# Will this change to a Trainium2 kernel pass its check?

The kernel runs 4 model parts in a row (lintf, samvit, mingru, tinystar) on the 8 cores of one Trainium2 chip. It is written with Tile and Bass and kept as a source tree under src/, which a build step joins into one file. The check builds it, runs it in the instruction-level simulator with the race detector on, and compares the outputs with a reference. The source before the change passes.

## The change

~~~diff
--- a/src/common/stream.py
+++ b/src/common/stream.py
@@ -1,5 +1,8 @@
+from src.common.isa import F32
 from src.common.lanes import Mark
-RING = 24
+RING = 32
+IN_FLIGHT = 1_100_000
+LARGE = 60_000
 class Batch:
     def __init__(self, name, loads, queue="sync"):
         self.name, self.loads, self.queue = name, loads, queue
@@ -10,7 +13,7 @@
         self.order, self.issued = [], 0
         self.begin()
     def begin(self):
-        self.count, self.live, self.done = [0] * RING, {}, []
+        self.count, self.live, self.done, self.flying = [0] * RING, {}, [], []
     def add(self, batches):
         self.order += batches
     def add_first(self, batches):
@@ -26,21 +29,36 @@
         if mark is not None:
             self.nc.sync.wait_ge(mark.sem, mark.count)
     def issue(self, batch):
+        large = size_of(batch.loads[0][0]) >= LARGE
+        groups = [[load] for load in batch.loads] if large else [batch.loads]
+        self.live[batch.name] = [self.load(group, getattr(self.nc, batch.queue)) for group in groups]
+    def load(self, loads, engine):
         slot = self.issued % RING
         self.issued += 1
-        engine = getattr(self.nc, batch.queue)
         if self.count[slot]:
             engine.wait_ge(self.ring[slot], self.count[slot])
-        for dst, src in batch.loads:
+        self.count[slot] += 16 * len(loads)
+        mark = Mark(self.ring[slot], self.count[slot])
+        if engine is self.nc.sync:
+            self.make_room(sum(size_of(dst) for dst, _ in loads), mark)
+        for dst, src in loads:
             engine.dma_start(out=dst, in_=src).then_inc(self.ring[slot], 16)
-        self.count[slot] += 16 * len(batch.loads)
-        mark = self.live[batch.name] = Mark(self.ring[slot], self.count[slot])
-        self.done += [(mark, dst) for dst, _ in batch.loads]
+        self.done += [(mark, dst) for dst, _ in loads]
         return mark
+    def make_room(self, size, mark):
+        while self.flying and sum(n for n, _ in self.flying) + size > IN_FLIGHT:
+            _, oldest = self.flying.pop(0)
+            self.nc.sync.wait_ge(oldest.sem, oldest.count)
+        self.flying.append((size, mark))
     def mark(self, *names):
         return [self.live.get(n) for n in names]
     def finish(self, done):
         for mark, ap in self.done:
             t = ap.tensor
             done.setdefault((mark.sem, mark.count), []).append(t[tuple(slice(None) for _ in t.shape)])
+def size_of(ap):
+    n = 4 if ap.dtype == F32 else 2
+    for k in ap.shape:
+        n *= k
+    return n
 
--- a/src/common/vectors.py
+++ b/src/common/vectors.py
@@ -9,6 +9,8 @@
     if joined:
         return [src[0:512, :].rearrange("(p k) n -> p k n", k=4), src[512:768, :].rearrange("(p k) n -> p k n", k=2)]
     return src.rearrange("(p k) n -> p k n", p=128)
+def pieces(tile, src, first, last, step):
+    return [(tile[:, k : k + step, :], src[:, k : k + step, :]) for k in range(first, last, step)]
 def wide_loads(vectors, stack):
     return [(stack[i : i + 1, : v.shape[0]], v.rearrange("(a n) -> a n", a=1)) for i, v in enumerate(vectors)]
 def tall_loads(vectors, stack):
--- a/src/lintf/loads.py
+++ b/src/lintf/loads.py
@@ -1,5 +1,5 @@
 from src.common.stream import Batch
-from src.common.vectors import tall_loads, tiled, wide_loads
+from src.common.vectors import pieces, tall_loads, tiled, wide_loads
 from src.lintf import config as C
 def batches(p):
     i, t = (lambda n: p.ins["lintf_" + n]), p.t
@@ -18,6 +18,6 @@
     ups = [Batch(f"l.up{k}", [(t("l.up")[:, k, :], up[:, k, :])]) for k in range(4)]
     vec = wide_loads([i(n) for n in C.WIDE_M], t("l.wide_m")) + tall_loads([i("b_mup")], t("l.tall"))
     out += [ups[0], Batch("l.vec", vec), Batch("l.rows2", rows[3:]), *ups[1:]]
-    out += [Batch(f"l.down{c}", [(t("l.down")[:, 8 * c : 8 * c + 8, :], down[:, 8 * c : 8 * c + 8, :])]) for c in range(2)]
+    out += [Batch(f"l.down{c}", pieces(t("l.down"), down, 8 * c, 8 * c + 8, 4)) for c in range(2)]
     return out
 
--- a/src/mingru/loads.py
+++ b/src/mingru/loads.py
@@ -1,9 +1,10 @@
 from src.common.stream import Batch
-from src.common.vectors import tall_loads, tiled
+from src.common.vectors import pieces, tall_loads, tiled
 from src.mingru import config as C
 def batches(p):
     i, t = (lambda n: p.ins["mingru_" + n]), p.t
-    plain = lambda name, src: Batch("m." + name, [(t("m." + name), i(src).rearrange("(k p) n -> p k n", p=128))])
+    plain = lambda name, src: Batch("m." + name, pieces(t("m." + name), i(src).rearrange("(k p) n -> p k n", p=128), 0, i(src).shape[0] // 128, 4))
+    split = lambda name, src: Batch("m." + name, pieces(t("m." + name), tiled(i(src)), 0, 4, 1))
     w = lambda name, src: Batch("m." + name, [(t("m." + name), tiled(i(src)))])
     row = lambda n: i(n).rearrange("(a n) -> a n", a=1)
     small = Batch("m.vec", tall_loads([i("b_u"), i("b_f")], t("m.vec")) + [
@@ -12,5 +13,5 @@
         (t("m.gm"), row("g_m").to_broadcast([C.ROWS, C.WIDTH])),
     ])
     own = [small, w("wf", "w_f"), w("wu", "w_u"), w("wy", "w_y"), plain("wo", "w_o")]
-    return own, [w("gate", "w_mgate"), w("up", "w_mup"), plain("down", "w_mdown")]
+    return own, [split("gate", "w_mgate"), split("up", "w_mup"), plain("down", "w_mdown")]
 
--- a/src/samvit/loads.py
+++ b/src/samvit/loads.py
@@ -1,6 +1,6 @@
 from concourse import bass
 from src.common.stream import Batch
-from src.common.vectors import tall_loads, tiled, wide_loads
+from src.common.vectors import pieces, tall_loads, tiled, wide_loads
 from src.samvit import config as C
 def batches(p, core):
     i, t = (lambda n: p.ins["samvit_" + n]), p.t
@@ -18,9 +18,9 @@
         w("wv", "w_v"),
         Batch("s.own", [(t("s.own"), pick(half))]),
         Batch("s.far", [(t("s.far"), pick(1 - half))]),
-        *[Batch(f"s.up{c}", [(t("s.up")[:, 2 * c : 2 * c + 2, :], up[:, 2 * c : 2 * c + 2, :])]) for c in range(3)],
+        *[Batch(f"s.up{c}", pieces(t("s.up"), up, 2 * c, 2 * c + 2, 1)) for c in range(3)],
     ]
     return first, [
-        *[Batch(f"s.down{c}", [(t("s.down")[:, 6 * c : 6 * c + 6, :], down[:, 6 * c : 6 * c + 6, :])]) for c in range(2)],
+        *[Batch(f"s.down{c}", pieces(t("s.down"), down, 6 * c, 6 * c + 6, 2)) for c in range(2)],
     ]
 
~~~

## Review

The change makes the stream keep a list of marks per batch and throttle the sync queue by bytes in flight. Which lines of src/common/stream.py define live, mark, wait and the order in which batches are issued before the change?

~~~text
$ cat -n src/common/stream.py | sed -n '1,60p'
1	from src.common.lanes import Mark
2	RING = 24
3	class Batch:
4	    def __init__(self, name, loads, queue="sync"):
5	        self.name, self.loads, self.queue = name, loads, queue
6	class Stream:
7	    def __init__(self, program):
8	        self.nc = program.nc
9	        self.ring = [program.tc.alloc_semaphore(f"load{i}") for i in range(RING)]
10	        self.order, self.issued = [], 0
11	        self.begin()
12	    def begin(self):
13	        self.count, self.live, self.done = [0] * RING, {}, []
14	    def add(self, batches):
15	        self.order += batches
16	    def add_first(self, batches):
17	        self.order[:0] = batches
18	    def through(self, name, after=None):
19	        self.hold(after)
20	        while True:
21	            batch = self.order.pop(0)
22	            self.issue(batch)
23	            if batch.name == name:
24	                return
25	    def hold(self, mark):
26	        if mark is not None:
27	            self.nc.sync.wait_ge(mark.sem, mark.count)
28	    def issue(self, batch):
29	        slot = self.issued % RING
30	        self.issued += 1
31	        engine = getattr(self.nc, batch.queue)
32	        if self.count[slot]:
33	            engine.wait_ge(self.ring[slot], self.count[slot])
34	        for dst, src in batch.loads:
35	            engine.dma_start(out=dst, in_=src).then_inc(self.ring[slot], 16)
36	        self.count[slot] += 16 * len(batch.loads)
37	        mark = self.live[batch.name] = Mark(self.ring[slot], self.count[slot])
38	        self.done += [(mark, dst) for dst, _ in batch.loads]
39	        return mark
40	    def mark(self, *names):
41	        return [self.live.get(n) for n in names]
42	    def finish(self, done):
43	        for mark, ap in self.done:
44	            t = ap.tensor
45	            done.setdefault((mark.sem, mark.count), []).append(t[tuple(slice(None) for _ in t.shape)])
~~~

Lines 28 to 41 show that live holds one Mark and that issue returns it; after the change live holds a list, mark returns a list of lists, and issue returns None. Hazards: callers of mark or issue meeting a list; a ring slot reused by another queue; sync blocking in make_room; exhausted semaphores. Who uses the stream's methods?

~~~text
$ grep -rnE '\.mark\(|\.issue\(|\.live|\.through\(|\.hold\(|stream|Stream|\.begin\(|\.finish\(' src
src/tinystar/query.py:11:    columns(p, t("t.cols"), parts, 3, p.stream.mark("t.vec"), p.act)
src/tinystar/query.py:14:    pool.after(p.stream.mark("t.vec")).tensor_copy(t("t.sel"), t("t.pick"))
src/tinystar/query.py:39:    p.stream.through("t.down", after=hT)
src/tinystar/query.py:81:    p.bank[bank].free = p.dve.after(m, p.stream.mark("t.vn")).tensor_copy(dst, src)
src/tinystar/mlp.py:12:    m = turned_product(p, p.bank[1], t("t.wo"), [(k, t("t.mT")[:, k, :]) for k in range(6)], B, 6, [mT, p.stream.mark("t.wo")], onto=True)
src/tinystar/mlp.py:28:    hid = up_gelu(p, t("t.hid"), x, t("t.up"), t("t.cols"), C.BIAS_UP, (0, 1, 2), h2s.there, [p.stream.mark("t.up")] * 3, per_bank=1)
src/tinystar/mlp.py:31:        steps = [(t("t.sel"), t("t.x1")[:, C.COLS[c]]), bias_row(p, t("t.eighth"), C.ROW_DOWN, C.COLS[c], C.TOTAL)] + [(t("t.hid")[:, j, :], t("t.down")[:, j, C.COLS[c]], hid[j], p.stream.mark("t.down")) for j in range(3)]
src/tinystar/loads.py:3:from src.common.stream import Batch
src/tinystar/attend.py:41:            lane = p.pe.after(m, p.stream.mark("t.vn"), v if j == 5 else None, p.bank[MIX].free)
src/samvit/mlp.py:23:        x1 = chain(p, out, [(other[:, k, :], t("s.far")[:, k, C.COLS[c]]) for k in range(3)], [heads.there, p.stream.mark("s.far")], part="next")
src/samvit/mlp.py:46:    p.stream.through("t.kn", after=h2[0])
src/samvit/mlp.py:47:    hid = up_gelu(p, t("s.hid"), t("s.h2T"), t("s.up"), t("s.cols"), C.BIAS_UP, (0, 1, 6, 7), h2, [p.stream.mark("s.up0", "s.up1", "s.up2")] * 3)
src/samvit/mlp.py:50:        steps += [(t("s.hid")[:, j, :], t("s.down")[:, j, C.COLS[c]], hid[j], p.stream.mark(f"s.down{j // 6}")) for j in range(12)]
src/samvit/loads.py:2:from src.common.stream import Batch
src/samvit/attend.py:13:    columns(p, p.t("s.cols"), parts, 1, p.stream.mark("s.vec"), p.act)
src/samvit/attend.py:50:    p.stream.through("s.up2", after=hT[0])
src/schedule.py:32:    p.stream.add_first(first[:2] + m_own[:1] + [vec])
src/schedule.py:34:        p.stream.add(batches)
src/schedule.py:39:    p.dve.after(p.stream.mark("t.vec")).tensor_scalar(p.t("t.eighth"), p.t("t.rows")[0:2, :], 0.125, None, ALU.mult)
src/schedule.py:44:        p.stream.add(l_loads.batches(p))
src/schedule.py:48:            p.stream.through("l.up0")
src/schedule.py:51:            p.stream.through("t.vec")
src/schedule.py:56:            p.stream.through("l.down1", after=states.here)
src/schedule.py:60:            p.stream.through("s.far", after=rows.here)
src/schedule.py:67:            p.stream.through("s.down1", after=heads.here)
src/schedule.py:71:            p.stream.through("m.gate", after=halves.here)
src/schedule.py:76:            p.stream.through("m.up", after=pieces.here)
src/schedule.py:81:            p.stream.through("m.down", after=trail.here)
src/schedule.py:88:            p.stream.through("t.vn")
src/schedule.py:95:            p.stream.hold(h2s.here)
src/common/stream.py:6:class Stream:
src/common/stream.py:11:        self.begin()
src/common/stream.py:13:        self.count, self.live, self.done = [0] * RING, {}, []
src/common/stream.py:19:        self.hold(after)
src/common/stream.py:22:            self.issue(batch)
src/common/stream.py:37:        mark = self.live[batch.name] = Mark(self.ring[slot], self.count[slot])
src/common/stream.py:41:        return [self.live.get(n) for n in names]
src/common/lanes.py:9:        return lambda *args, **how: self.lane.issue(op, False, args, how)
src/common/lanes.py:14:        self.begin()
src/common/lanes.py:38:        return lambda *args, **how: self.issue(op, True, args, how)
(64 lines in all)
~~~

The list shows callers of mark across several files, with the first 40 of 64 matches printed. The order of batches is set in src/schedule.py. Which batches are queued in which order, and with which holds?

~~~text
$ cat -n src/schedule.py | sed -n '1,80p'
1	from contextlib import ExitStack
2	from src.common import consts, exchange, outputs, slots, warm
3	from src.common.isa import ALU, FN
4	from src.common.program import Program
5	from src.lintf import attend as l_attend
6	from src.lintf import loads as l_loads
7	from src.lintf import mix as l_mix
8	from src.lintf import mlp as l_mlp
9	from src.lintf import plan as l_plan
10	from src.mingru import loads as m_loads
11	from src.mingru import mlp as m_mlp
12	from src.mingru import plan as m_plan
13	from src.mingru import scan as m_scan
14	from src.mingru import windows as m_windows
15	from src.samvit import attend as s_attend
16	from src.samvit import loads as s_loads
17	from src.samvit import mlp as s_mlp
18	from src.samvit import plan as s_plan
19	from src.samvit import scores as s_scores
20	from src.tinystar import attend as t_attend
21	from src.tinystar import keys as t_keys
22	from src.tinystar import loads as t_loads
23	from src.tinystar import mlp as t_mlp
24	from src.tinystar import plan as t_plan
25	from src.tinystar import query as t_query
26	from src.tinystar import total as t_total
27	PLAN = [*consts.PLAN, *slots.PLAN, *l_plan.PLAN, *s_plan.PLAN, *m_plan.PLAN, *t_plan.PLAN]
28	def fill(p, core):
29	    first, second = s_loads.batches(p, core)
30	    m_own, m_late = m_loads.batches(p)
31	    vec, kn, vn, t_first, t_late = t_loads.batches(p, core)
32	    p.stream.add_first(first[:2] + m_own[:1] + [vec])
33	    for batches in (first[2:], second, m_own[1:], [kn], m_late, t_first, [vn], t_late):
34	        p.stream.add(batches)
35	def ahead(p):
36	    s_attend.ahead(p)
37	    m_scan.ahead(p)
38	    t_query.ahead(p)
39	    p.dve.after(p.stream.mark("t.vec")).tensor_scalar(p.t("t.eighth"), p.t("t.rows")[0:2, :], 0.125, None, ALU.mult)
40	def run(tc, ins, outs):
41	    with ExitStack() as stack, tc.manual_schedule():
42	        p = Program(tc, ins, outs, PLAN, stack)
43	        t, nc = p.t, p.nc
44	        p.stream.add(l_loads.batches(p))
45	        side = nc.vector.snap(nc.vector.partition_id() // 4)
46	        p.gathered = slots.gathered(p)
47	        with p.section("lintf"):
48	            p.stream.through("l.up0")
49	            core = nc.sync.partition_id()
50	            fill(p, core)
51	            p.stream.through("t.vec")
52	            consts.make(p)
53	            nc.gpsimd.remote_dma_hostgen_rebase()
54	            k, mine = l_attend.stage(p)
55	            states = exchange.gather(p, "states", t("l.states"), t("l.mine").rearrange("p j f -> p (j f)"), mine)
56	            p.stream.through("l.down1", after=states.here)
57	            y = l_mlp.stage(p, l_mix.stage(p, k, states, ahead))
58	            warm.spin(p, 0, 10)
59	            rows = exchange.swap(p, "rows", t("l.pair")[:, 0, :], t("l.pair")[:, 1, :], y)
60	            p.stream.through("s.far", after=rows.here)
61	        with p.section("samvit"):
62	            s_attend.prepare(p)
63	            qk, v = s_attend.stage(p, side)
64	            m_windows.prepare(p)
65	            mT = s_scores.stage(p, qk, v)
66	            heads = exchange.swap(p, "heads", t("s.other"), t("s.mT").rearrange("p j r -> p (j r)"), mT)
67	            p.stream.through("s.down1", after=heads.here)
68	            s_mlp.early(p, mT)
69	            part = s_mlp.stage(p, heads)
70	            halves = exchange.scatter(p, "halves", t("s.halves"), t("s.part"), part, "R (m S j) c -> S (R m j) c", m=4, j=4)
71	            p.stream.through("m.gate", after=halves.here)
72	        with p.section("mingru"):
73	            p.act.engine.preload_act_table(FN.Silu)
74	            piece, y1 = m_windows.stage(p, None)
75	            pieces = exchange.gather(p, "pieces", t("m.pieces"), t("m.piece").rearrange("p k r -> p (k r)"), piece)
76	            p.stream.through("m.up", after=pieces.here)
77	            t_keys.turn(p, range(0, 12), (4, 5, 6, 7), t_keys.double(p))
78	            warm.spin(p, 1, 7)
79	            g = m_scan.stage(p, pieces)
80	            trail = exchange.scatter(p, "trail", t("m.gT"), t("m.g"), g)
~~~

The earlier list pointed at src/common/lanes.py. How does its after handle nested lists of marks and None, and how does it remember which counts were already met?

~~~text
$ cat -n src/common/lanes.py | sed -n '1,80p'
1	EPOCH = [0]
2	class Mark:
3	    def __init__(self, sem, count):
4	        self.sem, self.count, self.epoch = sem, count, EPOCH[0]
5	class Quiet:
6	    def __init__(self, lane):
7	        self.lane = lane
8	    def __getattr__(self, op):
9	        return lambda *args, **how: self.lane.issue(op, False, args, how)
10	class Lane:
11	    def __init__(self, name, engine, sem):
12	        self.name, self.engine, self.sem = name, engine, sem
13	        self.quiet = Quiet(self)
14	        self.begin()
15	    def begin(self):
16	        self.count, self.covered, self.seen, self.touched = 0, True, {}, {}
17	    def after(self, *marks):
18	        for m in marks:
19	            if isinstance(m, (list, tuple)):
20	                self.after(*m)
21	            elif m is not None and m.epoch == EPOCH[0] and self.seen.get(id(m.sem), 0) < m.count:
22	                self.engine.wait_ge(m.sem, m.count)
23	                self.seen[id(m.sem)] = m.count
24	        return self
25	    def issue(self, op, marked, args, how):
26	        for a in (*args, *how.values()):
27	            tensor = getattr(a, "tensor", None)
28	            if tensor is not None and tensor.name not in self.touched:
29	                self.touched[tensor.name] = a
30	        inst = getattr(self.engine, op)(*args, **how)
31	        self.covered = marked
32	        if not marked:
33	            return None
34	        inst.then_inc(self.sem, 1)
35	        self.count += 1
36	        return Mark(self.sem, self.count)
37	    def __getattr__(self, op):
38	        return lambda *args, **how: self.issue(op, True, args, how)
~~~

src/common/lanes.py lines 17 to 24 flatten nested lists and skip None and marks of an older epoch, so a list is accepted by after. src/schedule.py lines 42 to 80 give holds and through calls per section; they name Program and p.section, whose rules for semaphores and memory were not shown there. How does src/common/program.py begin and end a section, and what does it do with the stream and the semaphores?

~~~text
$ cat -n src/common/program.py | sed -n '1,80p'
1	from contextlib import contextmanager
2	from src.common.arena import Arena
3	from src.common.lanes import EPOCH, Lane
4	from src.common.stream import Stream
5	class Bank:
6	    def __init__(self, ap):
7	        self.ap, self.free = ap, None
8	class Program:
9	    def __init__(self, tc, ins, outs, plan, stack):
10	        self.tc, self.nc = tc, tc.nc
11	        nc = tc.nc
12	        self.ins = {k: v[tuple(slice(None) for _ in v.shape)] for k, v in ins.items()}
13	        self.outs = [v[:, :] for v in outs]
14	        engines = dict(pe=nc.tensor, act=nc.scalar, dve=nc.vector, pool=nc.gpsimd)
15	        self.lanes = {k: Lane(k, e, tc.alloc_semaphore("lane_" + k)) for k, e in engines.items()}
16	        self.pe, self.act, self.dve, self.pool = (self.lanes[k] for k in engines)
17	        self.arena = Arena(tc, plan, stack)
18	        self.pairs = self.arena.pairs
19	        self.bank = [Bank(self.pairs[i // 2][:, i % 2, :]) for i in range(8)]
20	        self.stream = Stream(self)
21	        self.entered = False
22	    def t(self, name):
23	        return self.arena.ap(name)
24	    @contextmanager
25	    def section(self, name):
26	        done = {}
27	        EPOCH[0] += 1
28	        with self.tc.tile_critical(name=name, done=done):
29	            for lane in self.lanes.values():
30	                lane.begin()
31	            for bank in self.bank:
32	                bank.free = None
33	            self.stream.begin()
34	            self.finished, self.foreign = {}, []
35	            yield
36	            self.stream.finish(done)
37	            for sem, count, ap in self.foreign:
38	                done.setdefault((sem, count), []).append(whole(ap))
39	            for lane in self.lanes.values():
40	                assert lane.covered, f"{name}: the last instructions of {lane.name} raise nothing"
41	                if lane.count:
42	                    late = [whole(a) for n, a in lane.touched.items() if n not in self.finished]
43	                    done.setdefault((lane.sem, lane.count), []).extend(late)
44	            for tensor, mark in self.finished.values():
45	                done.setdefault((mark.sem, mark.count), []).append(tensor)
46	    def finish(self, ap, mark):
47	        self.finished[ap.tensor.name] = (whole(ap), mark)
48	def whole(ap):
49	    t = ap.tensor
50	    return t[tuple(slice(None) for _ in t.shape)]
~~~

src/common/program.py line 33 zeroes the ring counts per section. The helpers that receive marks decide how lists are read. Where are chain, up_gelu, turned_product and bias_row defined, and which lines hold after calls?

~~~text
$ grep -rnE '^def |\.after\(|isinstance' src/common
src/common/mm.py:1:def chain(p, out, steps, ready=None, part=None):
src/common/mm.py:4:        lane = p.pe.after(ready, marks)
src/common/mm.py:7:def rows_by(xT, w, cols):
src/common/mm.py:9:def cols_by(xT, w, cols):
src/common/mm.py:11:def bias_row(p, stack, i, cols, rows):
src/common/mm.py:14:def bias_col(p, stack, i, cols, rows):
src/common/slots.py:15:def gathered(p):
src/common/turn.py:2:def bf16(bank, rows=128):
src/common/turn.py:4:def turn(p, src, banks, tiles, ready):
src/common/turn.py:11:            lane = p.pe.after(ready, p.bank[b].free)
src/common/turn.py:15:def scaled(p, lane, out, src, gain, bias, mark):
src/common/turn.py:18:            return lane.after(mark).tensor_scalar(out, src, gain, None, ALU.mult)
src/common/turn.py:19:        return lane.after(mark).tensor_scalar(out, src, gain, bias, ALU.mult, ALU.add)
src/common/turn.py:20:    return lane.after(mark).activation(out, src, FN.Identity, bias=0.0 if bias is None else bias, scale=gain)
src/common/norm.py:2:def statistics(p, x, chunks, stat, mean, root, eps, ready):
src/common/norm.py:5:        m = dve.after(ready).bn_stats(stat[:rows, i, :], x[:, c])
src/common/norm.py:6:    m = dve.after(m).bn_aggr(mean[:rows, :], stat[:rows, : len(chunks), :])
src/common/norm.py:7:    m = dve.after(m).tensor_scalar(root[:rows, :], mean[:rows, 1:2], eps, None, ALU.add)
src/common/norm.py:8:    return p.pool.after(m).tensor_tensor(root[:rows, :], root[:rows, :], p.t("half")[:rows, :], ALU.pow)
src/common/norm.py:9:def centred(p, out, x, mean, root, mark):
src/common/norm.py:11:    return p.dve.after(mark).tensor_scalar(out, x, mean[:rows, 0:1], root[:rows, :], ALU.subtract, ALU.mult)
src/common/norm.py:12:def centred_halves(p, out, pair, mean, root, shift, mark):
src/common/norm.py:14:    low = p.dve.after(mark).tensor_scalar(out[:, 0:512], pair[:, 0, :], mean[:rows, 0:1], root[:rows, :], ALU.subtract, ALU.mult)
src/common/norm.py:15:    m = p.act.after(mark).activation(shift[:rows, :], mean[:rows, 0:1], FN.Identity, scale=root[:rows, :])
src/common/norm.py:16:    m = p.act.after(m).activation(shift[:rows, :], shift[:rows, :], FN.Identity, scale=-1.0)
src/common/norm.py:17:    high = p.act.after(m).activation(out[:, 512:768], pair[:, 1, 0:256], FN.Identity, bias=shift[:rows, :], scale=root[:rows, :])
src/common/norm.py:19:def mean_square(p, x, junk, total, root, eps, ready):
src/common/norm.py:21:    m = p.act.after(ready).activation(junk, x, FN.Square, accum_out=total[:rows, :])
src/common/norm.py:22:    m = p.dve.after(m).tensor_scalar(root[:rows, :], total[:rows, :], 1.0 / n, eps, ALU.mult, ALU.add)
src/common/norm.py:23:    return p.pool.after(m).tensor_tensor(root[:rows, :], root[:rows, :], p.t("half")[:rows, :], ALU.pow)
src/common/warm.py:1:def spin(p, bank, count, after=None):
src/common/warm.py:6:        lane = p.pe.after(after, p.bank[bank].free)
src/common/outputs.py:1:def by_rank(p, out, gathered):
src/common/outputs.py:3:def by_fours(p, out, gathered, first, count, at):
src/common/arena.py:18:def pack(region, start, span, items):
src/common/arena.py:28:def check(plan):
src/common/arena.py:50:def shape_of(t):
src/common/lanes.py:19:            if isinstance(m, (list, tuple)):
src/common/lanes.py:20:                self.after(*m)
src/common/consts.py:12:def make(p):
(71 lines in all)
~~~

src/common/mm.py line 4 passes ready and marks to after. Shapes of mingru weights decide how pieces cuts them. What shapes does the plan file give to the tiles?

~~~text
$ grep -rnE '"[lsmt]\.[a-zA-Z0-9_]+"' src/mingru/plan.py
6:        ("m.vec", (2, 128), BF16),
7:        ("m.cols", (128, 3), F32),
8:        ("m.rows", (1, 512), BF16),
9:        ("m.ga", (64, 512), BF16),
10:        ("m.gm", (40, 512), BF16),
11:        ("m.fold", (128, 64), BF16),
12:        ("m.order", (64, 40), BF16),
15:        ("m.wy", (128, 4, 128), BF16),
16:        ("m.wu", (128, 4, 128), BF16),
17:        ("m.wf", (128, 4, 128), BF16),
18:        ("m.wo", (128, 8, 512), BF16),
21:        ("m.gate", (128, 4, 1536), BF16),
22:        ("m.up", (128, 4, 1536), BF16),
23:        ("m.down", (128, 12, 512), BF16),
25:    *pack("act", 0, (A, T), [("m.y1", (64, 768), BF16)]),
27:        ("m.total", (64, 2), F32),
28:        ("m.junk", (64, 512), BF16),
29:        ("m.xn", (64, 512), BF16),
30:        ("m.piece", (128, 4, 48), BF16),
33:        ("m.th", (128, 320), F32),
34:        ("m.keep", (128, 320), F32),
35:        ("m.feed", (128, 320), F32),
36:        ("m.trail", (128, 320), F32),
37:        ("m.side", (128, 320), F32),
38:        ("m.g", (128, 8, 40), BF16),
41:        ("m.xn2", (40, 512), BF16),
42:        ("m.h2T", (128, 4, 40), BF16),
43:        ("m.sg", (128, 12, 40), F32),
44:        ("m.hid", (128, 12, 40), BF16),
45:        ("m.y2", (40, 512), BF16),
46:        ("m.yT", (128, 2, 4, 40), BF16),
~~~

src/mingru/plan.py line 18 shows m.wo eight deep and line 23 m.down twelve deep, both multiples of four. The helper up_gelu was used with marks, and its definition was not among the printed lines. Where is it defined, and where is turned_product?

~~~text
$ grep -rnE 'def up_gelu|def turned_product|weights|dma_start|F32 =|loaded' src
src/tinystar/attend.py:26:def weights(p, g, m):
src/tinystar/attend.py:66:    by_keys = [weights(p, 0, marks[0])]
src/tinystar/attend.py:70:            by_keys.append(weights(p, g + 1, marks[g + 1]))
src/schedule.py:104:        nc.scalar.dma_start(out=p.outs[3], in_=t("t.all").rearrange("p s c -> p (s c)"))
src/common/isa.py:2:F32 = mybir.dt.float32
src/common/outputs.py:2:    p.nc.sync.dma_start(out=out.rearrange("(r p) f -> p r f", p=128), in_=gathered)
src/common/outputs.py:7:        p.nc.sync.dma_start(out=rows[first : first + count, j, :, :], in_=mine[at : at + count, j, :, :])
src/common/stream.py:35:            engine.dma_start(out=dst, in_=src).then_inc(self.ring[slot], 16)
src/common/gelu.py:3:def up_gelu(p, hid, xT, w, cols, bias, ring, ready, landed, per_bank=PER_BANK):
src/common/thin.py:1:def turned_product(p, bank, w, steps, rows, tiles, ready=None, onto=False):
src/build.py:83:        """scopes: the local names of the enclosing functions; top: whether n runs when the module is loaded."""
src/build.py:175:    def needs(a, b, seen):  # whether loading a needs b loaded first
~~~

up_gelu is at src/common/gelu.py line 3: does it index or flatten landed, which holds a list per chunk?

~~~text
$ cat -n src/common/gelu.py | sed -n '1,40p'
1	from src.common.isa import FN
2	PER_BANK = 4
3	def up_gelu(p, hid, xT, w, cols, bias, ring, ready, landed, per_bank=PER_BANK):
4	    tiles, rows, deep = hid.shape[1], hid.shape[2], xT.shape[1]
5	    marks = []
6	    for g in range(0, tiles, per_bank):
7	        bank = p.bank[ring[(g // per_bank) % len(ring)]]
8	        mine = range(g, min(g + per_bank, tiles))
9	        for j in mine:
10	            for k in range(deep):
11	                lane = p.pe.after(ready, landed[g // per_bank], bank.free)
12	                last = j == mine[-1] and k == deep - 1
13	                m = (lane if last else lane.quiet).matmul(bank.ap[:, (j - g) * rows : (j - g + 1) * rows], w[:, k, j * 128 : j * 128 + 128], xT[:, k, :], start=k == 0, stop=k == deep - 1)
14	        for j in mine:
15	            marks.append(p.act.after(m).activation(hid[:, j, :], bank.ap[:, (j - g) * rows : (j - g + 1) * rows], FN.Gelu_apprx_tanh, bias=cols[:, bias + j : bias + j + 1]))
16	        bank.free = marks[-1]
17	    return marks
~~~

turned_product at src/common/thin.py line 1 receives steps with marks and lists in ready. Does it pass each mark to after, or index into the tuple in a way that a list would break?

~~~text
$ cat -n src/common/thin.py | sed -n '1,30p'
1	def turned_product(p, bank, w, steps, rows, tiles, ready=None, onto=False):
2	    for i, (k, x, *marks) in enumerate(steps):
3	        for j in range(tiles):
4	            last = i == len(steps) - 1 and j == tiles - 1
5	            lane = p.pe.after(ready, marks, None if onto else bank.free)
6	            m = (lane if last else lane.quiet).matmul(
7	                bank.ap[:, j * rows : (j + 1) * rows], w[:, k, j * 128 : j * 128 + 128], x,
8	                start=i == 0 and j == 0 and not onto, stop=last, skip_group_check=True)
9	    return m
10	def add_rows(p, outs, src, mark, fresh=()):
11	    for j, out in enumerate(outs):
12	        lane = p.pe.after(mark)
13	        m = (lane if j == len(outs) - 1 else lane.quiet).matmul(out, src[:, j, :], p.t("ident"), start=j in fresh, stop=True, skip_group_check=True)
14	    return m
~~~

gelu.py line 11 and thin.py line 5 pass marks to after whole. The ring grows from 24 to 32 semaphores, and no line so far gave a pool size for semaphores nor a rule on counts at a section's end. Which lines in docs/ speak of the number of semaphores, of critical sections and done, and of outstanding DMAs?

~~~text
$ grep -rnE '256 semaphores|semaphores (per|each|in)|tile_critical|outstanding|done=|alloc_semaphore|free_semaphores' docs
(library or docs, not printed)
~~~

The docs grep gives 256 semaphores and points at docs/trainium-docs/programming-models/02-tile.md lines 147 to 173. What does that text demand of counts, resets and tiles under several keys?

~~~text
$ cat -n docs/trainium-docs/programming-models/02-tile.md | sed -n '144,174p'
(library or docs, not printed)
~~~

The docs text shows that in a section with done= values count from section entry, that a tile may stand under several keys, and that a core's own increment of a listed semaphore is held behind the count of the section before. The placement of s.far and AP.dtype stay open, weighed as small. Do the split loads and the larger ring run clean in the check?

## Verdict

1. The change cuts large batches into groups with a slot each, raises the ring to 32 and makes sync wait for its oldest load above a byte limit.
2. Before, live held one Mark for a batch; now it holds a list. Lane.after (lanes.py 17 to 24) recurses, and chain, up_gelu and turned_product hand marks to it whole, so readers in the section of the load wait for every group. The issue result has no use in through (stream.py 22).
3. make_room waits for loads already issued on sync in the same section, because begin empties flying. The loads themselves wait for no later instruction, so no cycle arises. The slot count is raised before the wait, but the new mark joins flying after it.
4. Slots: a reused slot is still waited for in load. Across sections counts restart, and for sections with done= the Tile text orders a core's own increments of listed semaphores behind the count of the section before and allows a tile under several keys.
5. Slices: m.wo is 8 deep and m.down 12, gate and up 4 (mingru/plan.py 18 to 23), so steps of 4 and 1 cover them.
6. The old reuse of a slot in the first section made sync wait for an early load. s.far still follows rows.here (schedule.py 60), after the y that is swapped at line 59.
7. The likely weightiest risk is a lost wait through changed slots or a missing group; point 2 closes the latter. Open: the placement of s.far, AP.dtype, and spare semaphores. All likely harmless.

Forecast: passes.

## The check

~~~text
tile_stack_lintf_samvit_mingru_tinystar.py: 46 modules, 1579 lines
Relative error of output 0 in the simulator: 2.730e-03
Relative error of output 1 in the simulator: 4.127e-03
Relative error of output 2 in the simulator: 5.179e-03
Relative error of output 3 in the simulator: 6.184e-03
1 passed
~~~

## What the pass rests on

The run passed with relative errors up to 6.184e-03, and the slots and lists ran clean. The patch keeps a batch's first group as the sole mark that readers see, while finish still lists each load. Do readers in the same section then lack an order with the later groups?

The list that src/common/stream.py stores in live makes readers in the same section that pass the batch's marks wait for every group of a split batch, each group having a ring semaphore of its own. With the first mark alone, the matmuls that read l.down for j from 4 to 7 wait for the first piece of l.down0, which covers j from 0 to 3. A piece holds 128*4*512*2 = 524288 bytes, so make_room lets two fly and orders the second piece ahead of nothing those matmuls wait for. The run should stop with a data race between a load and a matmul.

~~~diff
--- a/src/common/stream.py
+++ b/src/common/stream.py
@@ -31,7 +31,7 @@
     def issue(self, batch):
         large = size_of(batch.loads[0][0]) >= LARGE
         groups = [[load] for load in batch.loads] if large else [batch.loads]
-        self.live[batch.name] = [self.load(group, getattr(self.nc, batch.queue)) for group in groups]
+        self.live[batch.name] = [self.load(group, getattr(self.nc, batch.queue)) for group in groups][:1]
     def load(self, loads, engine):
         slot = self.issued % RING
         self.issued += 1
~~~

Data race: the build should pass, and the race detector should stop the run with RaceCondition between a DMA write of a later piece and a PE matmul that reads it, likely on l.down in the first section.

~~~text
tile_stack_lintf_samvit_mingru_tinystar.py: 46 modules, 1579 lines
E   concourse.bass_interp.WorkerRaceCondition: Worker process crashed during simulation: 1 (exit code 1), 2 (exit code 1), 3 (exit code 1), 4 (exit code 1), 5 (exit code 1), 6 (exit code 1), 7 (exit code 1), 8 (exit code 1)
E   Worker 1 raised bass_rust.RaceCondition: Single-core race (core 0)
E   READ(timed_kernel/l.down_106) without proper synchronization with prior op WRITE(timed_kernel/l.down_106) that updates load18 to 16, but this READ only waited on load18 >= 0. The prior op is SDMA packets on HWDGE queue of SP (qSPDynamicHW) engines 0,1,2,3,4,5,6,7,8,9,10,11,12,13,14,15 (#42 on engine 0).
E   Prior Instruction I-321 :  SP DMACopy wait:S[load16]>=16 out=[dt.bfloat16@timed_kernel/l.down_106_set+2048:[[8192, 128], [512, 4], [1, 512]]] in=[dt.bfloat16@lintf_w_mdown_set+262144:[[512, 128], [65536, 4], [1, 512]]] queue=qSPDynamicHW mode=Copy oob_is_err=True cce_op=AluOpType.bypass single_packet=False ant_dge_precooked=True  update:S[load18]+=16 layer=timed_kernel
E   Current Instruction I-618 :  PE Matmult wait:S[lane_act]>=23 out=[dt.float32@pair3_set+512:[[1024, 128], [1, 512]]] in=[dt.bfloat16@timed_kernel/l.down_106_set+2048:[[8192, 128], [1, 512]], dt.bfloat16@timed_kernel/l.hid_516_set+512:[[2048, 128], [1, 128]]] start_tensor_calc=False stop_tensor_calc=False tile_size=(128, 128) tile_position=(0, 0)  layer=timed_kernel
E   Prior WRITE AP: PhysicalAccessPattern(ap=[[8192, 128], [512, 4], [1, 512]], offset=2048, dtype=dt.bfloat16, dynamic_ap_info=None, memref='timed_kernel/l.down_106', memsetref='timed_kernel/l.down_106_set', shape_register=None, bass_ap=None)
E   Current READ AP: PhysicalAccessPattern(ap=[[8192, 128], [1, 512]], offset=2048, dtype=dt.bfloat16, dynamic_ap_info=None, memref='timed_kernel/l.down_106', memsetref='timed_kernel/l.down_106_set', shape_register=None, bass_ap=None)
E   Shadow view of prior WRITE:263
E   Shadow view of current READ:463
E   Prior Instruction Traceback:
E     File "test_sim_stack_lintf_samvit_mingru_tinystar.py", line 1161, in test_tile_stack_lintf_samvit_mingru_tinystar
E       _rtest()
E     File "test_sim_stack_lintf_samvit_mingru_tinystar.py", line 867, in test_tile_stack_lintf_samvit_mingru_tinystar
E       _ret = tile_stack_lintf_samvit_mingru_tinystar_kernel(tc, ins, outs)
E     File "src/main.py:16, in tile_stack_lintf_samvit_mingru_tinystar_kernel
E       schedule__run(tc, ins, outs)
E     File "src/schedule.py:56, in schedule__run
E       p.stream.through("l.down1", after=states.here)
E     File "src/common/stream.py:25, in through
E       self.issue(batch)
E     File "src/common/stream.py:34, in issue
E       self.live[batch.name] = [self.load(group, getattr(self.nc, batch.queue)) for group in groups][:1]
E     File "src/common/stream.py:45, in load
E       engine.dma_start(out=dst, in_=src).then_inc(self.ring[slot], 16)
E   Current Instruction Traceback:
E     File "test_sim_stack_lintf_samvit_mingru_tinystar.py", line 1161, in test_tile_stack_lintf_samvit_mingru_tinystar
E       _rtest()
E     File "test_sim_stack_lintf_samvit_mingru_tinystar.py", line 867, in test_tile_stack_lintf_samvit_mingru_tinystar
E       _ret = tile_stack_lintf_samvit_mingru_tinystar_kernel(tc, ins, outs)
E     File "src/main.py:16, in tile_stack_lintf_samvit_mingru_tinystar_kernel
E       schedule__run(tc, ins, outs)
E     File "src/schedule.py:57, in schedule__run
E       y = lintf_mlp__stage(p, lintf_mix__stage(p, k, states, schedule__ahead))
E     File "src/lintf/mlp.py:33, in lintf_mlp__stage
E       m = common_mm__chain(p, bank.ap, [common_mm__bias_row(p, t("l.rows"), lintf_config__ROW_DOWN, lintf_mix__ALL, 128)] + steps, bank.free, part="next")
E     File "src/common/mm.py:5, in common_mm__chain
E       m = (lane if last else lane.quiet).matmul(out, a, b, start=part != "next" and i == 0, stop=last, skip_group_check=part is not None)
E     File "src/common/lanes.py:9, in <lambda>
E       return lambda *args, **how: self.lane.issue(op, False, args, how)
E     File "src/common/lanes.py:30, in issue
E       inst = getattr(self.engine, op)(*args, **how)
E   caused by RuntimeError: in instruction I-618: OpDebugInfo(OpDebugInfoData { op_name: None, tensorizer_id: None, filename: Some("tile_stack_lintf_samvit_mingru_tinystar.py"), lineno: Some(94), bass_funcname: Some("common_lanes__Lane.issue"), kernel_name: Some("test_tile_stack_lintf_samvit_mingru_tinystar:timed_kernel"), 
E   (The other workers' errors are in this exception's `raised`, and on stderr.)
1 failed
~~~

## Why

The change cuts large batches in src/common/stream.py into groups, each with a ring semaphore, and keeps their marks as a list in live. Lane.after in src/common/lanes.py walks that list, so the matmuls on l.down wait for the pieces of its batches. That version passed. With the list cut to its first mark, the detector raised RaceCondition: a PE Matmult read l.down at offset 2048, having waited only for load18 >= 0, while the SP DMACopy that wrote those bytes raises load18 to 16. The runs do not isolate the ring of 32, the byte limit in make_room or the splits of other tiles. In these runs, the l.down matmuls held when they waited for the loads that wrote the bytes they read, and one raced when the mark of its piece was left out.

Read before the verdict: src/common/stream.py:1-60, src/schedule.py:1-80, src/common/lanes.py:1-80, src/common/program.py:1-80, src/common/gelu.py:1-40, src/common/thin.py:1-30, docs/trainium-docs/programming-models/02-tile.md:144-174.
